# Will this change to a Trainium2 kernel pass its check?

The kernel runs 3 model parts in a row (bertl, olmo1, exaone) on the 8 cores of one Trainium2 chip. It is written with Tile and Bass and kept as a source tree under src/, which a build step joins into one file. The check builds it, runs it in the instruction-level simulator with the race detector on, and compares the outputs with a reference. The source before the change passes.

## The change

~~~diff
--- a/src/bertl/ffn.py
+++ b/src/bertl/ffn.py
@@ -3,7 +3,7 @@
 from src.common import norms
 from src.common.banks import emptied, hold, keep_warm, turn, work
 from src.common.exchange import PAIR, to_peer
-from src.common.kit import ACT, ALU
+from src.common.kit import ACT, ALU, copy
 from src.common.stream import fetched, rows_view, slot
 def up(k, who):
     x = k.t[("h1", "h1_peer")[who]]
@@ -58,8 +58,7 @@
         engine = (k.act, k.dve)[z]
         engine.wait_ge(k.ready[b], r + 1)
         dst, src = k.t["y_part"][:, 4 * z : 4 * z + 4, :], k.bank[b][:, : 4 * TOK].rearrange("p (m c) -> p m c", m=4)
-        copy = k.act.copy(dst, src) if z == 0 else k.dve.tensor_copy(dst, src)
-        copy.then_inc(k.free[b])
+        copy(k, engine, dst, src).then_inc(k.free[b])
         k.pool.wait_ge(k.free[b], r + 1)
     to_peer(k, k.t["y_peer"][:].rearrange("p m c -> p (m c)"), k.t["y_part"][:].rearrange("p m c -> p (m c)"), "r_b_y")
     k.dve.wait_ge(k.sem("b_x1n"), 8)
--- a/src/bertl/plan.py
+++ b/src/bertl/plan.py
@@ -10,8 +10,7 @@
 T_ATT = T_OWN + 1
 T_NEXT = T_ATT + 12
 T_DOWN = T_NEXT + 3
-T_KEYS = T_DOWN + 2
-T_ROWS = T_KEYS + 4
+T_ROWS = T_DOWN + 2
 T_END = T_ROWS + 1
 L_MIX = 0
 L_NORM_A = L_MIX + 2
--- a/src/common/kit.py
+++ b/src/common/kit.py
@@ -14,6 +14,8 @@
         if name not in self.named:
             self.named[name] = self.tc.alloc_semaphore(name, fresh=name.startswith("r_"))
         return self.named[name]
+def copy(k, engine, out, src):
+    return k.act.copy(out, src) if engine is k.act else k.dve.tensor_copy(out, src)
 def over_tiles(ap, n):
     p, f = ap.shape
     return ap.unsqueeze(1).to_broadcast([p, n, f])
--- a/src/exaone/final.py
+++ b/src/exaone/final.py
@@ -1,5 +1,5 @@
 from src.common.banks import emptied, half_words, turn
-from src.common.kit import ALU
+from src.common.kit import ALU, copy
 from src.exaone.config import GM
 from src.exaone.project_out import normed
 from src.order import base
@@ -19,8 +19,7 @@
         engine = (k.act, k.dve)[z]
         engine.wait_ge(k.ready[b], r + 1)
         out, src = k.t["y2_rows"][:, z * 1024 : z * 1024 + 1024], half_words(k, b)[:16, :]
-        copy = k.act.copy(out, src) if z == 0 else k.dve.tensor_copy(out, src)
-        copy.then_inc(k.free[b])
+        copy(k, engine, out, src).then_inc(k.free[b])
     for z in range(2):
         k.pool.wait_ge(*emptied(k, turn, base("fin_rows", ring=1) + z))
     k.pool.sem_inc(k.sem("y2_done"), 1)
--- a/src/exaone/keys.py
+++ b/src/exaone/keys.py
@@ -1,28 +1,19 @@
-from src.bertl import plan as first
 from src.common.banks import half_words, turn
+from src.common.kit import copy
 from src.common.stream import fetched, slot
 from src.olmo1 import plan as before
 from src.order import base
-def early(k, j):
-    transposes(k, j, first.T_KEYS + j - 4)
-    if j == 4:
-        k.act.wait_ge(k.sem("pair_sent"), 32)
-    copy(k, j, first.T_KEYS + j - 4, k.act)
 def run(k, j):
-    transposes(k, j, base("keys", j, ring=1))
-    copy(k, j, base("keys", j, ring=1), (k.act, k.dve)[j % 2])
-def transposes(k, j, u):
-    b, r = turn(u)
+    b, r = turn(base("keys", j, ring=1))
     s = slot(k, before.N_KEYS + j // 4).rearrange("p (b a d) -> p b a d", b=8, a=8)
     fetched(k, k.pe, before.N_KEYS + j // 4)
     k.pe.wait_ge(k.free[b], r)
-    for half in range(2):
-        for a in range(8):
-            last = k.pe.transpose(half_words(k, b)[half * 64 : half * 64 + 64, a * 128 : a * 128 + 128], s[:, j % 4 * 2 + half, a, :], k.tab["ident"])
+    for a in range(8):
+        for half in range(2):
+            out = half_words(k, b)[half * 64 : half * 64 + 64, a * 128 : a * 128 + 128]
+            last = k.pe.transpose(out, s[:, j % 4 * 2 + half, a, :], k.tab["ident"])
     last.then_inc(k.ready[b])
-def copy(k, j, u, engine):
-    b, r = turn(u)
+    engine = (k.act, k.dve)[j % 2]
     engine.wait_ge(k.ready[b], r + 1)
-    done = k.act.copy(k.t["kt"][:, j, :], half_words(k, b)) if engine is k.act else k.dve.tensor_copy(k.t["kt"][:, j, :], half_words(k, b))
-    done.then_inc(k.free[b])
+    copy(k, engine, k.t["kt"][:, j, :], half_words(k, b)).then_inc(k.free[b])
 
--- a/src/exaone/loads.py
+++ b/src/exaone/loads.py
@@ -1,4 +1,3 @@
-from src.bertl import plan as early
 from src.common.banks import filled, turn
 from src.common.constants import fetch_rows
 from src.common.stream import Load, block, slot
@@ -15,7 +14,7 @@
         out.append(Load([(v[:, :4], src[:, :4]), (v[:, 4:], src[:, 4:])], release[z]))
     return out
 def keys(k):
-    return cache(k, before.N_KEYS, tensors(k)["k_past"], [filled(k, turn, base("keys", 3, ring=1)), filled(k, turn, early.T_KEYS + 3)])
+    return cache(k, before.N_KEYS, tensors(k)["k_past"], [filled(k, turn, base("keys", j, ring=1)) for j in (3, 7)])
 def weight_loads(k):
     w = tensors(k)
     out = [block(k, plan.N_Q, w["w_q"], 16, 256, None)]
--- a/src/olmo1/attention.py
+++ b/src/olmo1/attention.py
@@ -1,5 +1,5 @@
 from src.common.banks import emptied, filled, half_words, hold, turn, work
-from src.common.kit import ACT, ALU, X
+from src.common.kit import ACT, ALU, X, copy
 from src.olmo1.qkv import AT
 from src.order import base
 FIRST = [0, 512, 896, 1152]
@@ -42,8 +42,7 @@
     for a in range(t + 1):
         at = FIRST[a] + (t - a) * 128
         dst, src = k.t["pt2"][:, j, at : at + 128], out[:, a * 128 : a * 128 + 128]
-        copy = k.act.copy(dst, src) if j == 0 else k.dve.tensor_copy(dst, src)
-    copy.then_inc(k.free[b])
+        copy(k, engine, dst, src).then_inc(k.free[b])
 def mix(k, half, j):
     b, r = hold(base("mix", half, j, ring=2))
     for t in (2 * half, 2 * half + 1):
--- a/src/olmo1/down.py
+++ b/src/olmo1/down.py
@@ -1,4 +1,5 @@
 from src.common.banks import emptied, work
+from src.common.kit import copy
 from src.common.exchange import CREDIT, SENT, scatter
 from src.common.stream import fetched, rows_view, slot
 from src.olmo1 import plan
@@ -19,8 +20,7 @@
     if t >= 1 and n < 2:
         engine.wait_ge(k.sem(f"o_sent{t - 1}"), 16)
     dst = k.t["part"][:, n * 512 : n * 512 + 512]
-    copy = k.act.copy(dst, k.bank[b]) if n % 2 == 0 else k.dve.tensor_copy(dst, k.bank[b])
-    copy.then_inc(k.free[b])
+    copy(k, engine, dst, k.bank[b]).then_inc(k.free[b])
     if n == 3:
         send(k, t)
 def send(k, t):
--- a/src/olmo1/fold.py
+++ b/src/olmo1/fold.py
@@ -1,5 +1,5 @@
 from src.common.banks import emptied, turn, work
-from src.common.kit import ALU
+from src.common.kit import ALU, copy
 from src.common.stream import fetched, rows_view, slot
 from src.olmo1 import plan
 from src.olmo1.config import GA
@@ -24,8 +24,7 @@
             engine = (k.act, k.dve)[i % 2]
             engine.wait_ge(k.ready[b], r + 1)
             dst, src = w[:, 2 * i : 2 * i + 2, :], k.bank[b].rearrange("p (a n) -> p a n", a=2)
-            copy = k.act.copy(dst, src) if i % 2 == 0 else k.dve.tensor_copy(dst, src)
-            copy.then_inc(k.free[b])
+            copy(k, engine, dst, src).then_inc(k.free[b])
 def ready(k, engine, z):
     for i in range(4):
         engine.wait_ge(*emptied(k, work, plan.W_FOLD + 4 * z + i))
--- a/src/olmo1/oproj.py
+++ b/src/olmo1/oproj.py
@@ -1,6 +1,6 @@
 from src.common.banks import emptied, hold, work
 from src.common.exchange import ARRIVED, scatter
-from src.common.kit import ALU
+from src.common.kit import ALU, copy
 from src.common.stream import fetched, rows_view, slot
 from src.olmo1 import plan
 from src.order import base
@@ -15,13 +15,12 @@
     for j in range(2):
         mm = k.pe.matmul(k.bank[b], k.t["mix2"][:, j, t * 128 : t * 128 + 128], w[:, j, n * 512 : n * 512 + 512], start=j == 0, stop=j == 1)
     mm.then_inc(k.ready[b])
-    engine = (k.act, k.dve, k.act, k.act)[n]
+    engine = (k.act, k.dve)[n % 2]
     engine.wait_ge(k.ready[b], r + 1)
     if t >= 2 and n < 2:
         engine.wait_ge(k.sem(f"o_mid_sent{t - 2}"), 16)
     dst = k.t[f"part_o{t % 2}"][:, n * 512 : n * 512 + 512]
-    copy = k.act.copy(dst, k.bank[b]) if n != 1 else k.dve.tensor_copy(dst, k.bank[b])
-    copy.then_inc(k.free[b])
+    copy(k, engine, dst, k.bank[b]).then_inc(k.free[b])
     if n == 3:
         send(k, t)
 def send(k, t):
--- a/src/order.py
+++ b/src/order.py
@@ -10,8 +10,8 @@
     return out + [("mix", 1, 0), ("mix", 1, 1)]
 def ops(t):
     return [("op", t, n) for n in range(4)]
-MIDDLE = attention() + ops(2) + ops(3) + [("sum", 0), ("sum", 1), ("mean", 0), ("scale", 0)]
-MIDDLE += [("sum", 2), ("sum", 3), ("mean", 1), ("keys", 0), ("keys", 1), ("scale", 1), ("keys", 2), ("keys", 3)]
+MIDDLE = attention() + ops(2) + ops(3) + [("sum", 0), ("keys", 4), ("sum", 1), ("mean", 0), ("keys", 5), ("scale", 0), ("keys", 6), ("sum", 2), ("sum", 3), ("mean", 1)]
+MIDDLE += [("keys", 7), ("scale", 1)] + [("keys", j) for j in range(4)]
 G = [[(z, 1, i) for z in ("gate", "up")] for i in range(8)]
 D = [[("down", t, n) for n in range(4)] for t in range(4)]
 LAST = [(z, 0, i) for i in range(8) for z in ("gate", "up")] + D[0] + D[1] + [("red", 0), ("hand_over",), *G[0], ("rows", 0), *G[1], G[2][0]]
--- a/src/schedule.py
+++ b/src/schedule.py
@@ -104,8 +104,6 @@
         b_ffn.up(k, who)
     for who in (PEER, OWN):
         b_ffn.down(k, who)
-    for j in range(4, 8):
-        e_keys.early(k, j)
     b_norm_m.run(k)
 def olmo1(k):
     o_handoff.run(k)
~~~

## Review

Nothing has been printed yet beyond the diff, which moves key transposes 4 to 7 into the middle order and changes several copies. What does src/order.py hold around MIDDLE, and how does base turn an entry into a bank count?

~~~text
$ cat -n src/order.py | sed -n '1,80p'
1	from src.olmo1 import plan
2	def attention():
3	    ops = [("op", t, n) for t in range(2) for n in range(4)]
4	    out = []
5	    for i in range(13):
6	        out += [("scores", i)] * (i < 8) + [("weigh", i - 1)] * (1 <= i < 9) + [("turned", i - 3)] * (3 <= i < 11)
7	        if i == 8:
8	            out += [("mix", 0, 0), ("mix", 0, 1)]
9	        out += ops[2 * (i - 9) : 2 * (i - 8)] if i > 8 else []
10	    return out + [("mix", 1, 0), ("mix", 1, 1)]
11	def ops(t):
12	    return [("op", t, n) for n in range(4)]
13	MIDDLE = attention() + ops(2) + ops(3) + [("sum", 0), ("sum", 1), ("mean", 0), ("scale", 0)]
14	MIDDLE += [("sum", 2), ("sum", 3), ("mean", 1), ("keys", 0), ("keys", 1), ("scale", 1), ("keys", 2), ("keys", 3)]
15	G = [[(z, 1, i) for z in ("gate", "up")] for i in range(8)]
16	D = [[("down", t, n) for n in range(4)] for t in range(4)]
17	LAST = [(z, 0, i) for i in range(8) for z in ("gate", "up")] + D[0] + D[1] + [("red", 0), ("hand_over",), *G[0], ("rows", 0), *G[1], G[2][0]]
18	LAST += [("project",), G[2][1], ("head_norm",), G[3][0], ("rotate",), G[3][1], ("score",), G[4][0], ("red", 1), G[4][1], ("weights",), ("rows", 1), ("mix3",)]
19	LAST += [*G[5], ("mixed",), ("o3",), *G[6], *G[7], D[2][0], ("x31",), D[2][1], ("x31_norm",), *D[2][2:], ("gu3",), D[3][0], ("d3",), *D[3][1:]]
20	LAST += [("red", 2), ("rows", 2), ("fin",), ("fin_norm",), ("red", 3), ("rows", 3), ("fin_rows",)]
21	ORDER = MIDDLE + LAST
22	USES = {"scores": (1, 0, 0), "weigh": (0, 0, 0), "turned": (0, 1, 0), "mix": (0, 0, 1), "op": (1, 0, 0), "sum": (1, 0, 0), "mean": (0, 0, 1), "scale": (0, 0, 1)}
23	USES |= {"keys": (0, 1, 0), "gate": (1, 0, 0), "up": (0, 0, 0), "down": (1, 0, 0), "red": (1, 0, 0), "rows": (0, 1, 0), "hand_over": (0, 0, 0)}
24	USES |= {"project": (2, 0, 0), "head_norm": (1, 0, 0), "rotate": (1, 0, 0), "score": (1, 0, 2), "weights": (0, 1, 0), "mix3": (2, 0, 0), "mixed": (1, 0, 0)}
25	USES |= {"o3": (1, 0, 0), "x31": (1, 0, 0), "x31_norm": (1, 0, 0), "gu3": (1, 0, 0), "d3": (1, 0, 0), "fin": (1, 0, 0), "fin_norm": (1, 0, 0), "fin_rows": (0, 2, 0)}
26	BASE = {}
27	_at = (plan.W_END, plan.T_END, plan.L_END)
28	for _step in ORDER:
29	    BASE[_step] = _at
30	    _at = tuple(x + y for x, y in zip(_at, USES[_step[0]]))
31	def base(*step, ring=0):
32	    return BASE[step][ring]
~~~

The order file showed that base is a running count per ring, starting at the plan ends and advanced by USES, with keys using one unit of ring 1. In which order does src/schedule.py issue the steps, and is that the same order as MIDDLE?

~~~text
$ cat -n src/schedule.py | sed -n '1,80p'
1	from concourse import mybir
2	from src.bertl import attention as b_attention
3	from src.bertl import ffn as b_ffn
4	from src.bertl import loads as b_loads
5	from src.bertl import norm_a as b_norm_a
6	from src.bertl import norm_m as b_norm_m
7	from src.bertl import oproj as b_oproj
8	from src.bertl import plan as b_plan
9	from src.bertl import qkv as b_qkv
10	from src.bertl import rows as b_rows
11	from src.bertl import turn_x as b_turn_x
12	from src.bertl.config import OWN, PEER, VEC_ROWS
13	from src.bertl.config import VECTORS as B_VECTORS
14	from src.bertl.config import tensors as b_tensors
15	from src.common import arena, banks, constants, stream
16	from src.common.exchange import ARRIVED, AT_RANK0, SENT, rows_sent
17	from src.common.kit import BF, CORES, Kit
18	from src.exaone import ffn as e_ffn
19	from src.exaone import final as e_final
20	from src.exaone import keys as e_keys
21	from src.exaone import loads as e_loads
22	from src.exaone import project_out as e_out
23	from src.exaone import query as e_query
24	from src.exaone import setup as e_setup
25	from src.exaone import softmax as e_softmax
26	from src.exaone import values as e_values
27	from src.olmo1 import attention as o_attention
28	from src.olmo1 import down as o_down
29	from src.olmo1 import fold as o_fold
30	from src.olmo1 import gate_up as o_gate_up
31	from src.olmo1 import handoff as o_handoff
32	from src.olmo1 import loads as o_loads
33	from src.olmo1 import norm_m as o_norm_m
34	from src.olmo1 import oproj as o_oproj
35	from src.olmo1 import plan as o_plan
36	from src.olmo1 import qkv as o_qkv
37	from src.olmo1 import reduce as o_reduce
38	from src.olmo1 import trig as o_trig
39	from src.olmo1.config import tensors as o_tensors
40	from src.order import ORDER
41	def run(tc, ins, outs):
42	    k = Kit(tc, ins, outs)
43	    nc = tc.nc
44	    arena.place(k)
45	    banks.place(k)
46	    pid = k.sp.partition_id()
47	    k.dram["y0"] = nc.dram_tensor("y0_rows_dram", [768, 1024], BF)
48	    with tc.tile_critical(name="layers", done=finished(k)):
49	        body(k, pid)
50	    for arm in tc.SwitchCoreId([mybir.EngineType.SP], n=128):
51	        if arm.logical % CORES == 0:
52	            nc.sync.dma_start(out=outs[0][:, :], in_=k.dram["y0"][:, :])
53	            for t in range(4):
54	                if t == 3:
55	                    nc.sync.dma_start(out=outs[2][:, :], in_=k.t["y2_rows"][:])
56	                nc.sync.dma_start(out=outs[1][t * 128 : t * 128 + 128, :], in_=k.t[f"rows{t}"][:])
57	def finished(k):
58	    ends = {f"rows{t}": (k.sem(f"r_y1_{t}"), 4 * AT_RANK0) for t in range(4)} | {"y2_rows": (k.sem("y2_done"), 1)}
59	    done = {(k.sem("r_y0"), AT_RANK0): [k.dram["y0"][:, :]], (k.sem("end"), 1): [k.psum[:]]}
60	    kin = {n: arena.kin(k, n) for n in ends}
61	    for name, tensor in k.t.items():
62	        end = ends.get(name) or next((ends[n] for n in kin if name in kin[n]), (k.sem("end"), 1))
63	        done.setdefault(end, []).append(tensor[:])
64	    return done
65	def body(k, pid):
66	    constants.fetch(k)
67	    constants.fetch_rows(k, k.act, k.t["b_raw"], [b_tensors(k)[n] for n in B_VECTORS], "b_vec_in")
68	    k.pool.wait_ge(k.sem("full1"), 32)
69	    constants.fetch_rows(k, k.pool, k.t["o_raw"], [o_tensors(k)[n] for n in ("g_a", "g_m")], "o_vec_in")
70	    o_loads.fetch_small(k)
71	    e_loads.fetch_small(k)
72	    loads = b_loads.weight_loads(k) + o_loads.weight_loads(k, e_loads.keys(k)) + e_loads.weight_loads(k)
73	    stream_loads(k, loads, pid)
74	    bertl(k)
75	    olmo1(k)
76	    for step in ORDER:
77	        STEPS[step[0]](k, *step[1:])
78	    end(k)
79	def stream_loads(k, loads, pid):
80	    b_loads.fetch_block_rows(k, pid)
~~~

The schedule follows ORDER after bertl and olmo1. The dropped pair_sent wait suggests that kt memory shares bytes with another tile. Where does the arena, named in the schedule, put its tiles?

~~~text
$ cat -n src/common/arena.py | sed -n '1,80p'
1	from src.common.kit import BF, F32
2	SLOTS, SLOT = 15, 8192
3	CONST, RING = 0, 11264
4	WORK = RING + SLOTS * SLOT
5	END = WORK + 78592
6	SIZE = {BF: 2, F32: 4}
7	CONSTANTS = {
8	    "tab": (0, [128, 560], BF),
9	    "ones_f": (1248, [128, 128], F32),
10	    "ones_h": (1760, [128, 2, 128], BF),
11	    "eps": (2272, [128, 2], F32),
12	    "b_vec": (2304, [128, 70], F32),
13	    "b_raw": (2656, [70, 128], BF),
14	    "scaled_bq": (2912, [128, 2], F32),
15	    "y0": (3072, [128, 8, 96], BF),
16	    "rows_mine0": (6656, [128, 2, 512], BF),
17	    "prod": (3072, [64, 4, 8, 4], F32),
18	    "y0_rows": (4608, [96, 1024], BF),
19	    "trig": (6656, [128, 2, 512], BF),
20	    "o_vec": (8704, [128, 32], F32),
21	    "e_vec": (8832, [128, 32], F32),
22	    "e_gain": (8960, [128, 2], F32),
23	    "turn": (8992, [128, 3, 128], F32),
24	    "mean64": (10528, [128, 128], F32),
25	    "hid3": (11040, [128, 4, 16], BF),
26	    "one_col": (11168, [128, 1], F32),
27	}
28	BERTL = {
29	    "tab_f": (53248, [128, 560], F32),
30	    "xb": (0, [128, 3, 1024], BF),
31	    "xo": (8704, [96, 1024], BF),
32	    "xt": (10752, [128, 8, 384], BF),
33	    "xot": (16896, [128, 8, 96], BF),
34	    "q": (18432, [128, 2, 384], BF),
35	    "k": (19968, [128, 2, 384], BF),
36	    "v": (21504, [128, 3, 256], BF),
37	    "p": (23040, [128, 4, 384], BF),
38	    "pt0": (26112, [128, 2, 3, 384], BF),
39	    "pt1": (53248, [128, 2, 3, 384], BF),
40	    "stat": (30720, [128, 3, 12], F32),
41	    "mix": (30880, [128, 8, 2, 3, 16], BF),
42	    "mixr": (32416, [128, 8, 96], BF),
43	    "x1": (33952, [128, 8, 96], F32),
44	    "sq": (37024, [128, 8, 96], BF),
45	    "rstd": (38560, [128, 2, 96], F32),
46	    "h1": (39328, [128, 8, 96], BF),
47	    "x1n": (40864, [128, 8, 96], F32),
48	    "hid": (43936, [128, 2, 16, 96], BF),
49	    "h1_peer": (10752, [128, 8, 96], BF),
50	    "y_peer": (12288, [128, 8, 96], BF),
51	    "y_part": (68608, [128, 8, 96], BF),
52	    "y": (50080, [128, 8, 96], F32),
53	}
54	OLMO1 = {
55	    "nt": (0, [128, 8, 8, 64], BF),
56	    "nord": (8192, [128, 8, 512], BF),
57	    "ab": (16384, [128, 2, 2, 512], BF),
58	    "diag_g": (18432, [128, 16, 128], BF),
59	    "q2": (20480, [128, 2, 512], BF),
60	    "k2": (22528, [128, 2, 512], BF),
61	    "v2": (24576, [128, 4, 256], BF),
62	    "p2": (26624, [128, 4, 512], BF),
63	    "pt2": (30720, [128, 2, 1280], BF),
64	    "n0": (53248, [128, 8, 64], F32),
65	    "n0_sq": (55296, [128, 8, 64], BF),
66	    "nb": (56320, [128, 8, 64], BF),
67	    "root2": (50176, [128, 2, 64], F32),
68	    "o_raw": (57856, [32, 128], BF),
69	    "trig_raw": (58112, [128, 2, 4, 2, 64], BF),
70	    "fsum": (60416, [128, 2, 96], F32),
71	    "stat2": (50688, [128, 3, 8], F32),
72	    "part_o0": (16384, [128, 2048], BF),
73	    "part_o1": (8192, [128, 2048], BF),
74	    "recv_o0": (39936, [128, 2048], BF),
75	    "recv_o1": (44032, [128, 2048], BF),
76	    "recv_o2": (61440, [128, 2048], BF),
77	    "recv_o3": (65536, [128, 2048], BF),
78	    "ht0": (0, [128, 8, 16, 32], BF),
79	    "ht1": (8192, [128, 8, 16, 32], BF),
80	    "hid2": (16384, [128, 8, 256], BF),
~~~

The schedule showed that the banks module is placed right after the arena, and the diff showed that the key copies use its turn ring. How do turn, filled, emptied and half_words map a count to a bank and a wait value?

~~~text
$ cat -n src/common/banks.py | sed -n '1,80p'
1	from src.common.kit import BF, F32
2	WORK, TURN, HOLD = (0, 1, 2, 3), (4, 5), (6, 7)
3	def work(u):
4	    return WORK[u % 4], u // 4
5	def turn(u):
6	    return TURN[u % 2], u // 2
7	def hold(u):
8	    return HOLD[u % 2], u // 2
9	def place(k):
10	    k.psum = k.nc.alloc_psum_tensor("psum", [128, 4096], F32)
11	    k.bank = [k.psum[:, b * 512 : b * 512 + 512] for b in range(8)]
12	    k.ready = [k.sem(f"ready{b}") for b in range(8)]
13	    k.free = [k.sem(f"free{b}") for b in range(8)]
14	def half_words(k, b):
15	    return k.bank[b].bitcast(BF)
16	def keep_warm(k, b, n):
17	    for _ in range(n):
18	        k.pe.matmul(k.bank[b], k.tab["ident"], k.t["tab"][:, :512], start=True, stop=True)
19	def filled(k, ring, u):
20	    b, r = ring(u)
21	    return k.ready[b], r + 1
22	def emptied(k, ring, u):
23	    b, r = ring(u)
24	    return k.free[b], r + 1
~~~

The order file showed that the second model's plan supplies the base counts for ORDER. What are the ring ends T_END, W_END and L_END in that plan?

~~~text
$ cat -n src/olmo1/plan.py | sed -n '1,60p'
1	from src.bertl import plan as before
2	W_FOLD = before.W_END
3	W_QKV = W_FOLD + 12
4	QKV_ORDER = "q0 k0 rq0 q1 rk0 k1 rq1 v0 rk1 v1 v2 v3".split()
5	W_END = W_QKV + len(QKV_ORDER)
6	T_VEC = before.T_NEXT
7	T_TRIG = T_VEC + 1
8	T_END = before.T_END
9	L_NORM = before.L_END
10	L_END = L_NORM + 2
11	N_QKV = before.N_END
12	N_KEYS = N_QKV + 3
13	N_O = N_KEYS + 2
14	N_GU = N_O + 1
15	N_DOWN = N_GU + 8
16	N_END = N_DOWN + 4
17	NTH = 2
~~~

The banks lines show turn alternating banks 4 and 5 with one free increment expected per use. In src/olmo1/attention.py, how often does the copy of a turned block increment free, with the old loop and the changed one?

~~~text
$ cat -n src/olmo1/attention.py | sed -n '1,65p'
1	from src.common.banks import emptied, filled, half_words, hold, turn, work
2	from src.common.kit import ACT, ALU, X
3	from src.olmo1.qkv import AT
4	from src.order import base
5	FIRST = [0, 512, 896, 1152]
6	def scores(k, u):
7	    if u == 0:
8	        for n in ("rq0", "rk0", "rq1", "rk1", "v3"):
9	            k.pe.wait_ge(*emptied(k, work, AT[n]))
10	    t, j = u // 2, u % 2
11	    n = t * 128 + 128
12	    b, r = work(base("scores", u))
13	    ps = k.bank[b]
14	    k.pe.wait_ge(k.free[b], r)
15	    k.pe.matmul(ps[:, :n], k.t["q2"][:, j, t * 128 : n], k.t["k2"][:, j, :n], start=True, stop=False)
16	    k.pe.matmul(ps[:, n - 128 : n], k.tab["ident"], k.tab["causal"], start=False, stop=True).then_inc(k.ready[b])
17	    k.dve.wait_ge(k.ready[b], r + 1)
18	    k.dve.tensor_reduce(k.t["stat2"][:, 0, u : u + 1], ps[:, :n], X, ALU.max, negate=True).then_inc(k.sem("o_max"))
19	    k.act.wait_ge(k.sem("o_max"), u + 1)
20	    if u >= 4:
21	        k.act.wait_ge(*filled(k, turn, base("turned", u - 4, ring=1)))
22	    stat = k.t["stat2"]
23	    k.act.activation(k.t["p2"][:, u % 4, :n], ps[:, :n], ACT.Exp, bias=stat[:, 0, u : u + 1], accum_out=stat[:, 1, u : u + 1]).then_inc(k.free[b])
24	def weigh(k, u):
25	    n, stat = u // 2 * 128 + 128, k.t["stat2"]
26	    k.dve.wait_ge(*emptied(k, work, base("scores", u)))
27	    k.dve.reciprocal(stat[:, 2, u : u + 1], stat[:, 1, u : u + 1]).then_inc(k.sem("o_inv"))
28	    k.dve.wait_ge(k.sem("o_inv"), u + 1)
29	    p = k.t["p2"][:, u % 4, :n]
30	    k.dve.tensor_scalar(p, p, stat[:, 2, u : u + 1], None, ALU.mult).then_inc(k.sem("o_weighed"))
31	def turned(k, u):
32	    t, j = u // 2, u % 2
33	    b, r = turn(base("turned", u, ring=1))
34	    out = half_words(k, b)
35	    k.pe.wait_ge(k.sem("o_weighed"), u + 1)
36	    k.pe.wait_ge(k.free[b], r)
37	    for a in range(t + 1):
38	        last = k.pe.transpose(out[:, a * 128 : a * 128 + 128], k.t["p2"][:, u % 4, a * 128 : a * 128 + 128], k.tab["ident"])
39	    last.then_inc(k.ready[b])
40	    engine = (k.act, k.dve)[j]
41	    engine.wait_ge(k.ready[b], r + 1)
42	    for a in range(t + 1):
43	        at = FIRST[a] + (t - a) * 128
44	        dst, src = k.t["pt2"][:, j, at : at + 128], out[:, a * 128 : a * 128 + 128]
45	        copy = k.act.copy(dst, src) if j == 0 else k.dve.tensor_copy(dst, src)
46	    copy.then_inc(k.free[b])
47	def mix(k, half, j):
48	    b, r = hold(base("mix", half, j, ring=2))
49	    for t in (2 * half, 2 * half + 1):
50	        k.pe.wait_ge(*emptied(k, turn, base("turned", 2 * t + j, ring=1)))
51	    k.pe.wait_ge(k.free[b], r)
52	    last = 2 * half + 1
53	    for a in range(last + 1):
54	        skip = 128 if a == last else 0
55	        at = FIRST[a] + half * 256 - a * 128
56	        mm = k.pe.matmul(k.bank[b][:, skip:256], k.t["v2"][:, a, j * 128 : j * 128 + 128], k.t["pt2"][:, j, at + skip : at + 256], start=a == 0, stop=a == last)
57	    mm.then_inc(k.ready[b])
58	    k.act.wait_ge(k.ready[b], r + 1)
59	    k.act.copy(k.t["mix2"][:, j, half * 256 : half * 256 + 256], k.bank[b][:, :256]).then_inc(k.free[b])
~~~

The old turned loop increments free once after the last copy; the changed loop increments inside, giving t + 1 increments per step. The arena lines printed so far list the CONSTANTS, BERTL and part of the OLMO1 regions, without kt. Where does kt lie, and which tiles does the rest of src/common/arena.py place on the same bytes?

~~~text
$ cat -n src/common/arena.py | sed -n '80,159p'
80	    "hid2": (16384, [128, 8, 256], BF),
81	    "gate": (20480, [128, 2, 256], F32),
82	    "recv": (22528, [128, 2, 2048], BF),
83	    "part": (30720, [128, 2048], BF),
84	    "x2": (35840, [128, 16, 64], F32),
85	    "c2": (53248, [128, 2, 16, 32], F32),
86	    "sq2": (57344, [128, 2, 16, 32], BF),
87	    "hb": (59392, [128, 2, 16, 32], BF),
88	    "mix2": (48128, [128, 2, 512], BF),
89	    "rows_mine1": (8192, [128, 2, 512], BF),
90	    "y1t": (51200, [128, 4, 16, 16], BF),
91	    "rows0": (53248, [128, 2048], BF),
92	    "rows1": (57344, [128, 2048], BF),
93	    "rows2": (0, [128, 2048], BF),
94	    "rows3": (4096, [128, 2048], BF),
95	    "kt": (61440, [128, 8, 1024], BF),
96	    "ones_g": (77824, [128, 128], F32),
97	}
98	EXAONE = {
99	    "dup": (61440, [128, 2, 3, 128], F32),
100	    "cs_raw": (64512, [1, 2, 32], BF),
101	    "cs": (64640, [1, 2, 128], F32),
102	    "e_raw": (65664, [32, 128], BF),
103	    "gain_raw": (65920, [2, 2, 64], BF),
104	    "turn_sin": (66176, [128, 3, 128], F32),
105	    "x3e": (39936, [128, 8, 256], BF),
106	    "o3e": (44032, [128, 8, 256], BF),
107	    "qf": (48128, [128, 3, 16], F32),
108	    "qf_sq": (48320, [128, 48], F32),
109	    "root3": (48512, [128, 2, 48], F32),
110	    "qr": (48896, [128, 5, 16], BF),
111	    "qp": (49056, [128, 4, 2, 8, 4], BF),
112	    "stat3": (50688, [128, 8], F32),
113	    "vn": (51072, [16, 64], BF),
114	    "d3e": (61440, [128, 8, 256], BF),
115	    "p3": (65536, [128, 1024], BF),
116	    "pt3": (67584, [128, 8, 128], BF),
117	    "diag": (69632, [128, 4, 64], F32),
118	    "mix3": (72704, [128, 64], F32),
119	    "mix3e": (72960, [128, 4, 64], BF),
120	    "mt3": (73472, [128, 2, 16], BF),
121	    "sq3": (73536, [128, 16, 16], F32),
122	    "part3": (74560, [128, 16], F32),
123	    "t3": (74624, [128, 16, 16], F32),
124	    "x31": (75648, [128, 16, 16], F32),
125	    "x31b": (76672, [128, 16, 16], BF),
126	    "o3m": (77184, [128, 256], BF),
127	    "d3m": (65536, [128, 256], BF),
128	    "y2": (66048, [128, 16, 16], BF),
129	    "y2_rows": (68608, [16, 2048], BF),
130	    "gate3": (78336, [128, 4, 16], F32),
131	    "one_row": (67712, [1, 128], F32),
132	}
133	def kin(k, name):
134	    found, todo = {name}, [name]
135	    while todo:
136	        lo, hi = k.span[todo.pop()]
137	        todo += (new := {n for n, (a, b) in k.span.items() if a < hi and lo < b} - found)
138	        found |= new
139	    return found
140	def place(k):
141	    nc = k.nc
142	    base = (nc.sbuf_base + 31) // 32 * 32
143	    slab = nc.alloc_sbuf_tensor("slab", [128, END // 4], F32)
144	    areas = [(CONST, RING, CONSTANTS), (WORK, END, BERTL), (WORK, END, OLMO1), (WORK, END, EXAONE)]
145	    areas.append((RING, WORK, {f"slot{i}": (i * SLOT, [128, SLOT // 2], BF) for i in range(SLOTS)}))
146	    for start, end, plan in areas:
147	        for name, (at, shape, dtype) in plan.items():
148	            size = SIZE[dtype]
149	            for n in shape[1:]:
150	                size *= n
151	            assert start + at + size <= end, name
152	            k.span[name] = (start + at, start + at + size)
153	            k.t[name] = nc.alloc_sbuf_tensor_at(name, shape, dtype, offset=base + start + at)
~~~

The plan printed so far takes T_END from the first model's plan, which the change shortens by four turn units. What are the ring and load counts in src/bertl/plan.py before that change?

~~~text
$ cat -n src/bertl/plan.py | sed -n '1,50p'
1	W_QKV = 0
2	W_ATT = W_QKV + 7
3	W_NEXT = W_ATT + 12
4	W_OUT = W_NEXT + 1
5	W_UP = W_OUT + 8
6	W_END = W_UP + 16
7	T_X = 0
8	T_VEC = T_X + 3
9	T_OWN = T_VEC + 1
10	T_ATT = T_OWN + 1
11	T_NEXT = T_ATT + 12
12	T_DOWN = T_NEXT + 3
13	T_KEYS = T_DOWN + 2
14	T_ROWS = T_KEYS + 4
15	T_END = T_ROWS + 1
16	L_MIX = 0
17	L_NORM_A = L_MIX + 2
18	L_DOWN = L_NORM_A + 2
19	L_NORM_M = L_DOWN + 2
20	L_END = L_NORM_M + 2
21	N_QK, N_V, N_O, N_UP, N_DOWN = 0, 1, 2, 4, 8
22	N_END = N_DOWN + 4
~~~

The change moves the fourth copy of each op from k.act to k.dve. In src/olmo1/oproj.py, which waits order the copies, the send and the sums?

~~~text
$ cat -n src/olmo1/oproj.py | sed -n '1,60p'
1	from src.common.banks import emptied, hold, work
2	from src.common.exchange import ARRIVED, scatter
3	from src.common.kit import ALU
4	from src.common.stream import fetched, rows_view, slot
5	from src.olmo1 import plan
6	from src.order import base
7	def run(k, t, n):
8	    b, r = work(base("op", t, n))
9	    if n == 0:
10	        fetched(k, k.pe, plan.N_O)
11	        for j in range(2):
12	            k.pe.wait_ge(*emptied(k, hold, base("mix", t // 2, j, ring=2)))
13	    k.pe.wait_ge(k.free[b], r)
14	    w = rows_view(slot(k, plan.N_O), 2, 2048)
15	    for j in range(2):
16	        mm = k.pe.matmul(k.bank[b], k.t["mix2"][:, j, t * 128 : t * 128 + 128], w[:, j, n * 512 : n * 512 + 512], start=j == 0, stop=j == 1)
17	    mm.then_inc(k.ready[b])
18	    engine = (k.act, k.dve, k.act, k.act)[n]
19	    engine.wait_ge(k.ready[b], r + 1)
20	    if t >= 2 and n < 2:
21	        engine.wait_ge(k.sem(f"o_mid_sent{t - 2}"), 16)
22	    dst = k.t[f"part_o{t % 2}"][:, n * 512 : n * 512 + 512]
23	    copy = k.act.copy(dst, k.bank[b]) if n != 1 else k.dve.tensor_copy(dst, k.bank[b])
24	    copy.then_inc(k.free[b])
25	    if n == 3:
26	        send(k, t)
27	def send(k, t):
28	    for n in range(4):
29	        k.pool.wait_ge(*emptied(k, work, base("op", t, n)))
30	    scatter(k, k.t[f"recv_o{t}"][:], k.t[f"part_o{t % 2}"][:], f"r_o_mid{t}", "R (S c) f -> S (R c) f", sent=f"o_mid_sent{t}")
31	def add_up(k, t):
32	    b, r = work(base("sum", t))
33	    k.pe.wait_ge(k.sem(f"r_o_mid{t}"), ARRIVED)
34	    k.pe.wait_ge(k.free[b], r)
35	    for m in range(16):
36	        mm = k.pe.matmul(k.bank[b][:, m * 16 : m * 16 + 16], k.t[f"recv_o{t}"][:, m * 128 : m * 128 + 128], k.tab["sum16"], start=True, stop=True)
37	    mm.then_inc(k.ready[b])
38	    k.dve.wait_ge(k.ready[b], r + 1)
39	    ps = k.bank[b][:, :256].rearrange("p (z m c) -> p z m c", z=2, m=8)
40	    res = k.t["y0"][:, :, 32 + t * 16 : 48 + t * 16].unsqueeze(1).to_broadcast([128, 2, 8, 16])
41	    k.dve.tensor_tensor(k.t["x2"][:, :, t * 16 : t * 16 + 16].rearrange("p (z m) c -> p z m c", z=2), ps, res, ALU.add).then_inc(k.free[b])
~~~

Hazards named: early free on banks 4 and 5, mix reading pt2 early, kt slice 4 over y_part without pair_sent, ab under part_o on k.dve. The arena lines put kt at 61440 in steps of 2048, so slice 4 begins at 69632, inside y_part (68608, 1536 bytes, ends 70144). Which lines of src wait for pair_sent or increment it, and which touch y_part?

~~~text
$ grep -rnE 'pair_sent|y_part|to_peer|r_b_y' src
src/bertl/ffn.py:5:from src.common.exchange import PAIR, to_peer
src/bertl/ffn.py:35:    to_peer(k, k.t["h1_peer"][:].rearrange("p m c -> p (m c)"), k.t["h1"][:].rearrange("p m c -> p (m c)"), "r_b_h1")
src/bertl/ffn.py:60:        dst, src = k.t["y_part"][:, 4 * z : 4 * z + 4, :], k.bank[b][:, : 4 * TOK].rearrange("p (m c) -> p m c", m=4)
src/bertl/ffn.py:64:    to_peer(k, k.t["y_peer"][:].rearrange("p m c -> p (m c)"), k.t["y_part"][:].rearrange("p m c -> p (m c)"), "r_b_y")
src/bertl/ffn.py:66:    k.dve.wait_ge(k.sem("r_b_y"), PAIR)
src/schedule.py:129:    k.pool.wait_ge(k.sem("pair_sent"), 32)
src/common/arena.py:51:    "y_part": (68608, [128, 8, 96], BF),
src/common/exchange.py:18:def to_peer(k, out, src, arrival):
src/common/exchange.py:22:        k.pool.remote_dma(out, src, remote_sem=k.sem(arrival), local_sem=k.sem("pair_sent"), pid=peer.peer_pid, routing_id=peer.peer_routing_id,
src/exaone/keys.py:9:        k.act.wait_ge(k.sem("pair_sent"), 32)
~~~

The arena lines put part_o0 at 16384 over ab. What order do the waits in src/olmo1/qkv.py give between the uses of ab and the op copies that now run on k.dve for n = 3?

~~~text
$ cat -n src/olmo1/qkv.py | sed -n '1,65p'
1	from src.common.banks import emptied, filled, turn, work
2	from src.common.exchange import ARRIVED
3	from src.common.kit import ACT, ALU
4	from src.common.stream import rows_view, slot
5	from src.olmo1 import plan
6	from src.olmo1.config import SCALE
7	from src.olmo1.fold import ready
8	AT = {n: plan.W_QKV + i for i, n in enumerate(plan.QKV_ORDER)}
9	PAIRS = "q0 k0 q1 k1".split()
10	def run(k):
11	    nat = k.t["nt"][:].rearrange("p s m (t c) -> p m t s c", t=4)
12	    b, r = work(AT["q0"])
13	    k.pe.wait_ge(k.free[b], r)
14	    k.pe.wait_ge(k.sem("r_o_n"), ARRIVED)
15	    for z in range(3):
16	        ready(k, k.pe, z)
17	    k.dve.wait_ge(k.sem("r_o_n"), ARRIVED)
18	    k.dve.wait_ge(*emptied(k, turn, plan.T_TRIG))
19	    for name in plan.QKV_ORDER:
20	        b, r = work(AT[name])
21	        k.pe.wait_ge(k.free[b], r)
22	        if name[0] == "r":
23	            rotate(k, name[1:], b)
24	        elif name[0] == "v":
25	            values(k, int(name[1]), b)
26	        else:
27	            j = int(name[1])
28	            w = rows_view(slot(k, plan.N_QKV + "qk".index(name[0])), 16, 256)
29	            for m in range(8):
30	                mm = k.pe.matmul(k.bank[b][:], w[:, m, j * 128 : j * 128 + 128], nat[:, m], start=m == 0, stop=m == 7)
31	            mm.then_inc(k.ready[b])
32	            trig(k, name, b)
33	        if name == "q1":
34	            natural_order(k, nat)
35	def trig(k, name, b):
36	    i = PAIRS.index(name)
37	    k.dve.wait_ge(*filled(k, work, AT[name]))
38	    if i >= 2:
39	        k.dve.wait_ge(*filled(k, work, AT["r" + PAIRS[i - 2]]))
40	    for z in range(2):
41	        op = k.dve.tensor_tensor(k.t["ab"][:, i % 2, z, :], k.bank[b][:], k.t["trig"][:, z, :], ALU.mult)
42	    op.then_inc(k.free[b])
43	def rotate(k, pair, b):
44	    i = PAIRS.index(pair)
45	    k.pe.wait_ge(*emptied(k, work, AT[pair]))
46	    k.pe.matmul(k.bank[b][:], k.tab["ident"], k.t["ab"][:, i % 2, 0, :], start=True, stop=False)
47	    k.pe.matmul(k.bank[b][:], k.tab["rot128"], k.t["ab"][:, i % 2, 1, :], start=False, stop=True).then_inc(k.ready[b])
48	    k.act.wait_ge(*filled(k, work, AT["r" + pair]))
49	    dst = k.t[pair[0] + "2"][:, int(pair[1]), :]
50	    k.act.activation(dst, k.bank[b][:], ACT.Copy, scale=SCALE if pair[0] == "q" else 1.0).then_inc(k.free[b])
51	def natural_order(k, nat):
52	    for m in range(8):
53	        k.dve.tensor_copy(k.t["nord"][:, m, :].rearrange("p (t s c) -> p t s c", t=4, s=8), nat[:, m]).then_inc(k.sem("o_nord"))
54	def values(k, t, b):
55	    w = rows_view(slot(k, plan.N_QKV + 2), 16, 256)
56	    k.pe.wait_ge(k.sem("o_nord"), 8)
57	    for m in range(8):
58	        mm = k.pe.matmul(k.bank[b][:, :256], k.t["nord"][:, m, t * 128 : t * 128 + 128], w[:, m, :], start=m == 0, stop=m == 7)
59	    mm.then_inc(k.ready[b])
60	    k.act.wait_ge(*filled(k, work, AT[f"v{t}"]))
61	    k.act.copy(k.t["v2"][:, t, :], k.bank[b][:, :256]).then_inc(k.free[b])
~~~

The qkv lines close ab: k.dve writes precede k.pe reads at lines 46 to 47, and op copies follow k.pe's ready. The pair_sent hazard stays open. With these lines the bank-5 hazard stands. What does the check on the changed kernel report?

## Verdict

1. In attention.py the old turned (lines 42 to 46) copied t + 1 blocks and incremented free[b] once, after the loop. The change puts then_inc inside the loop, so a step gives t + 1 increments.
2. T_END becomes 23 (T_DOWN 20 + 2 + 1), so even u uses bank 5: turned(0) r = 11, turned(2) r = 12, turned(4) r = 13. turned(2) has t = 1 and two act copies; its first raises free5 to 13, which satisfies the PE wait of turned(4) (line 36) while the second copy may still read columns 128 to 255. turned(4) writes them.
3. Other order: PE also waits o_weighed 5 (line 35), from weigh(4), which order.py line 6 places before turned(2); scores(7) needs older frees. No line read orders turned(4) after the second copy. mix(0,0) (line 50) may likewise read pt2 early.
4. Act makes both increments, so a data race is likelier than a semaphore race; the detector's rule for that was not seen.
5. kt slice 4 (69632) overlaps y_part (68608 to 70144) and loses pair_sent: open, also a data race if it fires.
6. Oproj n = 3 on dve: n = 1 already waits o_mid_sent on dve (line 21); ab is covered by PE order, qkv.py lines 41 to 47. This hazard is closed.

Forecast: data race.

## The check

~~~text
tile_stack_bertl_olmo1_exaone.py: 47 modules, 1791 lines
E   concourse.bass_interp.WorkerRaceCondition: Worker process crashed during simulation: 1 (exit code 1), 2 (exit code 1), 3 (exit code 1), 4 (exit code 1), 5 (exit code 1), 6 (exit code 1), 7 (exit code 1), 8 (exit code 1)
E   Worker 1 raised bass_rust.PsumBankConflict: PSUM bank conflict (core 0): PE WRITE(psum) and the earlier Activation READ(psum) both use PSUM bank 5, partitions 0-31, and nothing orders them: the earlier instruction is Activation instruction #116 and engine PE is only synchronized with Activation instructions through #115. Two engines may not access one 2048-byte PSUM bank within the same 32-partition quadrant at the same time, reads included and whether or not their bytes overlap (here partitions 0-127 on Activation and 0-127 on PE): the bank is one single-ported RAM per partition and the hardware does not arbitrate. On trn2 the NEFF runs to completion and NRT reports TRAINIUM_NC_ERROR_TYPE_PSUM_COLLISION (NRT_EXEC_COMPLETED_WITH_ERR, code 1004), a colliding read can return corrupted data and a colliding Activation or DVE write is mostly dropped; measured for every pairing of a PE write, an Activation read or write and a DVE read or write in one block, clean across quadrants and across banks. Order the two with a semaphore wait, or put them on different banks. (neuron-cc's schedul
E   Prior Instruction I-2946 : ACT TensorCopy out=[dt.bfloat16@timed_kernel/pt2_145_set+512:[[2560, 128], [1, 128]]] in=[dt.bfloat16@psum_set+5248:[[8192, 128], [1, 128]]]  update:S[free5]++1 layer=timed_kernel
E   Current Instruction I-2980 :  PE Matmult wait:S[free5]>=13 out=[dt.bfloat16@psum_set+5120:[[8192, 128], [1, 128]]] in=[dt.bfloat16@timed_kernel/tab_94_set:[[560, 128], [1, 128]], dt.bfloat16@timed_kernel/p2_144_set:[[2048, 128], [1, 128]]] start_tensor_calc=True stop_tensor_calc=True is_transpose=True tile_size=(128, 128) tile_position=(0, 0)  layer=timed_kernel
E   Prior READ AP: PhysicalAccessPattern(ap=[[8192, 128], [1, 128]], offset=5248, dtype=dt.bfloat16, dynamic_ap_info=None, memref='psum', memsetref='psum_set', shape_register=None, bass_ap=None)
E   Current WRITE AP: PhysicalAccessPattern(ap=[[8192, 128], [1, 128]], offset=5120, dtype=dt.bfloat16, dynamic_ap_info=None, memref='psum', memsetref='psum_set', shape_register=None, bass_ap=None)
E   Prior Instruction Traceback:
E     File "test_sim_stack_bertl_olmo1_exaone.py", line 1161, in test_tile_stack_bertl_olmo1_exaone
E       _rtest()
E     File "test_sim_stack_bertl_olmo1_exaone.py", line 867, in test_tile_stack_bertl_olmo1_exaone
E       _ret = tile_stack_bertl_olmo1_exaone_kernel(tc, ins, outs)
E     File "src/main.py:6, in tile_stack_bertl_olmo1_exaone_kernel
E       schedule__run(tc, ins, outs)
E     File "src/schedule.py:49, in schedule__run
E       schedule__body(k, pid)
E     File "src/schedule.py:77, in schedule__body
E       schedule__STEPS[step[0]](k, *step[1:])
E     File "src/olmo1/attention.py:45, in olmo1_attention__turned
E       common_kit__copy(k, engine, dst, src).then_inc(k.free[b])
E     File "src/common/kit.py:18, in common_kit__copy
E       return k.act.copy(out, src) if engine is k.act else k.dve.tensor_copy(out, src)
E   Current Instruction Traceback:
E     File "test_sim_stack_bertl_olmo1_exaone.py", line 1161, in test_tile_stack_bertl_olmo1_exaone
E       _rtest()
E     File "test_sim_stack_bertl_olmo1_exaone.py", line 867, in test_tile_stack_bertl_olmo1_exaone
E       _ret = tile_stack_bertl_olmo1_exaone_kernel(tc, ins, outs)
E     File "src/main.py:6, in tile_stack_bertl_olmo1_exaone_kernel
E       schedule__run(tc, ins, outs)
E     File "src/schedule.py:49, in schedule__run
E       schedule__body(k, pid)
E     File "src/schedule.py:77, in schedule__body
E       schedule__STEPS[step[0]](k, *step[1:])
E     File "src/olmo1/attention.py:38, in olmo1_attention__turned
E       last = k.pe.transpose(out[:, a * 128 : a * 128 + 128], k.t["p2"][:, u % 4, a * 128 : a * 128 + 128], k.tab["ident"])
E   (The other workers' errors are in this exception's `raised`, and on stderr.)
1 failed
~~~

## Finding the cause

The check answered with a PSUM conflict on bank 5: PE waits free5 at 13 while ACT instruction 116 reads, as read from attention.py lines 38 and 45. Does the changed turned function increment free inside its loop or once on the last copy?

~~~text
$ cat -n src/olmo1/attention.py | sed -n '30,52p'
30	    k.dve.tensor_scalar(p, p, stat[:, 2, u : u + 1], None, ALU.mult).then_inc(k.sem("o_weighed"))
31	def turned(k, u):
32	    t, j = u // 2, u % 2
33	    b, r = turn(base("turned", u, ring=1))
34	    out = half_words(k, b)
35	    k.pe.wait_ge(k.sem("o_weighed"), u + 1)
36	    k.pe.wait_ge(k.free[b], r)
37	    for a in range(t + 1):
38	        last = k.pe.transpose(out[:, a * 128 : a * 128 + 128], k.t["p2"][:, u % 4, a * 128 : a * 128 + 128], k.tab["ident"])
39	    last.then_inc(k.ready[b])
40	    engine = (k.act, k.dve)[j]
41	    engine.wait_ge(k.ready[b], r + 1)
42	    for a in range(t + 1):
43	        at = FIRST[a] + (t - a) * 128
44	        dst, src = k.t["pt2"][:, j, at : at + 128], out[:, a * 128 : a * 128 + 128]
45	        copy(k, engine, dst, src).then_inc(k.free[b])
46	def mix(k, half, j):
47	    b, r = hold(base("mix", half, j, ring=2))
48	    for t in (2 * half, 2 * half + 1):
49	        k.pe.wait_ge(*emptied(k, turn, base("turned", 2 * t + j, ring=1)))
50	    k.pe.wait_ge(k.free[b], r)
51	    last = 2 * half + 1
52	    for a in range(last + 1):
~~~

The message names ACT instruction 116 as the unproven reader of bank 5, from line 45 of attention.py. Which other changed copies in src are called through the new helper?

~~~text
$ grep -rnE 'copy\(k, ' src
src/olmo1/down.py:23:    copy(k, engine, dst, k.bank[b]).then_inc(k.free[b])
src/olmo1/fold.py:27:            copy(k, engine, dst, src).then_inc(k.free[b])
src/olmo1/attention.py:45:        copy(k, engine, dst, src).then_inc(k.free[b])
src/olmo1/oproj.py:23:    copy(k, engine, dst, k.bank[b]).then_inc(k.free[b])
src/bertl/ffn.py:61:        copy(k, engine, dst, src).then_inc(k.free[b])
src/common/kit.py:17:def copy(k, engine, out, src):
src/exaone/final.py:22:        copy(k, engine, out, src).then_inc(k.free[b])
src/exaone/keys.py:18:    copy(k, engine, k.t["kt"][:, j, :], half_words(k, b)).then_inc(k.free[b])
~~~

The printed text showed the increment inside the loop at attention.py line 45; the grep listed seven uses of the helper, without showing whether the others sit in an inner loop over one bank. Does the check pass once turned raises free once, after its last copy?

The message names a PsumBankConflict on bank 5: a PE transpose of attention.py line 38, waiting for free5 at 13, writes the bank while ACT instruction 116 of line 45 still counts as reading it; PE is synchronized with ACT through 115. The read starts at element 5248, 128 past the bank's start at 5120, so it is the second block. With T_END 23, turned(2) has r = (23 + 2) // 2 = 12 and t = 1, hence two copies. The first raises free5 from 12 to 13, which is the value that turned(4), r = (23 + 4) // 2 = 13, waits for at line 36. The change set this off by moving then_inc into the loop at line 45; before it, one increment followed the last copy.

~~~diff
--- a/src/olmo1/attention.py
+++ b/src/olmo1/attention.py
@@ -42,7 +42,8 @@
     for a in range(t + 1):
         at = FIRST[a] + (t - a) * 128
         dst, src = k.t["pt2"][:, j, at : at + 128], out[:, a * 128 : a * 128 + 128]
-        copy(k, engine, dst, src).then_inc(k.free[b])
+        done = copy(k, engine, dst, src)
+    done.then_inc(k.free[b])
 def mix(k, half, j):
     b, r = hold(base("mix", half, j, ring=2))
     for t in (2 * half, 2 * half + 1):
~~~

The bank 5 conflict should be gone, since free then rises once per turned step, after its last copy. The check likely passes; the remaining doubt is the copy into kt slice 4 at 69632, over y_part, whose wait for pair_sent the change removed and whose order was not proved by the lines read.

~~~text
tile_stack_bertl_olmo1_exaone.py: 47 modules, 1792 lines
Relative error of output 0 in the simulator: 3.034e-03
Relative error of output 1 in the simulator: 5.762e-03
Relative error of output 2 in the simulator: 8.779e-03
1 passed
~~~

## Why

In src/olmo1/attention.py the change moved then_inc(k.free[b]) into the copy loop of turned, so a step raised free t + 1 times instead of once. turned(2), with t = 1, makes two ACT copies out of PSUM bank 5 into pt2; the first raised free5 from 12 to 13, the value that the PE transposes of turned(4) wait for. The check reported a PsumBankConflict: the PE write to bank 5, waiting for free5 at 13, was unordered with an ACT read starting at the second block. Putting one increment back on the last copy, with no other edit, made the check pass, which isolates this cause. In these runs, turned failed when each copy in its loop raised free and held when the last copy alone did.

Read before the verdict: src/order.py:1-80, src/schedule.py:1-80, src/common/arena.py:1-80, src/common/banks.py:1-80, src/olmo1/plan.py:1-60, src/olmo1/attention.py:1-65, src/common/arena.py:80-159, src/bertl/plan.py:1-50, src/olmo1/oproj.py:1-60, src/olmo1/qkv.py:1-65.
